# Will this change to a Trainium2 kernel pass its check?

The kernel runs 3 model parts in a row (gemma, jetmoe, whisper) on the 8 cores of one Trainium2 chip. It is written with Tile and Bass and kept as a source tree under src/, which a build step joins into one file. The check builds it, runs it in the instruction-level simulator with the race detector on, and compares the outputs with a reference. The source before the change passes.

## The change

~~~diff
--- a/src/common/plan.py
+++ b/src/common/plan.py
@@ -116,7 +116,7 @@
         "gathered": (1, 2, 3, 4, 5, 7),
         "dense": (1, 2, 3, 6),
         "cut": ({"vector": 0, "scalar": 1}, {"vector": 2, "scalar": 3}, {"vector": 4}, {"scalar": 5}),
-        "turned": ((6, 7), (6, 7), (6, 7), (6, 7)),
+        "turned": ((6, 7), (0, 1), (6, 7), (6, 7)),
         "sums": ({"vector": 0, "scalar": 1}, {"vector": 2, "scalar": 3}, {"vector": 2}, {"scalar": 3}),
     },
     "whisper": {
--- a/src/gemma/loads.py
+++ b/src/gemma/loads.py
@@ -42,8 +42,7 @@
     k.map.free(f"w{g}")
     for name in ("w_gate", "w_up"):
         k.w_all[name, g] = k.map.tile(f"w{g}", f"{name}{g}", [P, 16, 384])
-    loads = [main_rows(k, name, g, 4) for name in ("w_gate", "w_up")]
-    k.stream.section(f"gemma_gate_up{g}", loads, after=after, window=[(0, 4)])
+    k.stream.section(f"gemma_gate_up{g}", [main_rows(k, name, g, 8) for name in ("w_gate", "w_up")], after=after)
 def load_down(k, region, count, old=None):
     k.map.free(old or region)
     rows = k.ins["w_down"].rearrange("(n i p) c -> n p i c", p=P, i=2)
--- a/src/gemma/oproj.py
+++ b/src/gemma/oproj.py
@@ -14,9 +14,8 @@
     nc = k.nc
     y = k.map.bank("y", [P, COLS], turn=t)
     pairs = [(k.mixT[t][:, i // 2, i % 2, :], k.wo[:, i, :]) for i in range(16)]
-    yield from accumulate_in_steps(nc, y[:], pairs, (7, 15))
+    yield from accumulate_in_steps(nc, y[:], pairs, (7,))
     square_sum(nc, y[:], k.mine[t][:, 0:1], k.junk[:], ROOT_D)
-    yield
     nc.vector.tensor_tensor(out=k.yg[t][:], in0=y[:], in1=k.g_a2[:], op=ALU.mult)
 def scale(k, t, n):
     i, ones = 2 * "yxz".index(n), k.const.ones[landed_rows(t), 0:1]
@@ -24,7 +23,6 @@
 def residual(k, t):
     r = scale(k, t, "y")
     scaled_sum(k.nc, k.x1[:, t, :], k.yg[t][:], r, k.xs[:, t, :])
-    yield
     square_sum(k.nc, k.x1[:, t, :], k.mine[t][:, 1:2], k.junk[:], ROOT_D)
 def mlp_input(k, t):
     nc, x1 = k.nc, k.x1[:, t, :]
--- a/src/gemma/order_attention.py
+++ b/src/gemma/order_attention.py
@@ -80,33 +80,30 @@
     run(k.a3, 1)
     run(a2)
 def output(k):
-    o0, o1, o2, k.o3 = (output_projection(k, t) for t in range(NT))
-    r0, r1, *k.residuals = (residual(k, t) for t in range(NT))
+    o0, o1, o2, o3 = (output_projection(k, t) for t in range(NT))
     run(o0, 1)
     run(k.a3, 1)
-    run(o0, 2)
+    run(o0)
     run(k.a3)
+    run(o1, 1)
     share(k, 0, "y")
-    run(o0)
-    run(o1, 3)
+    run(o1)
+    run(o2, 1)
+    share(k, 1, "y")
+    k.warm(5, 5)
+    residual(k, 0)
+    run(o2)
+    mlp_input(k, 0)
     k.warm(3, 5)
-    share(k, 1, "y")
-    run(o1)
-    run(r0, 1)
-    run(o2, 1)
-    mlp_input(k, 0)
-    run(r0)
-    run(o2, 2)
-    k.warm(2, 5)
+    residual(k, 1)
+    k.warm(5, 5)
     share(k, 2, "y")
-    run(r1, 1)
-    run(o2)
-    run(k.o3, 1)
+    run(o3, 1)
+    share(k, 0, "x")
     mlp_input(k, 1)
     load_gate_up(k, 1, k.last_x1T)
-    run(r1)
-    share(k, 0, "x")
-    run(k.o3, 2)
+    run(o3)
+    k.warm(4, 5)
 def attention_half(k):
     for part in (begin, project, attention, output):
         part(k)
--- a/src/gemma/order_mlp.py
+++ b/src/gemma/order_mlp.py
@@ -3,26 +3,23 @@
 from src.gemma.down import down, output_columns
 from src.gemma.loads import load_down, load_gate_up
 from src.gemma.mlp import gate_up, gate_up_pipeline, send_hidden
-from src.gemma.oproj import mlp_input, mlp_scale, share
+from src.gemma.oproj import mlp_input, mlp_scale, residual, share
 from src.gemma.plan import place_hidden
 def first_units(k):
     k.hid = {}
     place_hidden(k, range(3))
     s0, s1, s2, s3 = (mlp_scale(k, t) for t in range(NT))
     u0, u1, u2, u3 = (gate_up(k, 0, t, t) for t in range(NT))
-    r2, r3 = k.residuals
+    share(k, 3, "y")
+    share(k, 1, "x")
     run(u0, 1)
-    share(k, 3, "y")
-    run(k.o3)
-    share(k, 1, "x")
-    run(r2, 1)
+    residual(k, 2)
     run(u0, 1)
+    share(k, 2, "x")
     mlp_input(k, 2)
-    run(r2)
     run(s0, 1)
     run(u0, 1)
-    share(k, 2, "x")
-    run(r3)
+    residual(k, 3)
     run(s0)
     run(u0)
     run(u1, 2)
--- a/src/jetmoe/combine.py
+++ b/src/jetmoe/combine.py
@@ -48,9 +48,10 @@
 def copy_sums(k, g):
     for cols, ob, name in sum_places(k, g):
         copy(k.nc, DVE if name == "vector" else ACT, k.near[in_batch(g)[0]][0:OWN, 0, cols], ob)
-def sum_batch(k, i):
+def sum_batch(k, i, dummies=0):
     for g in BATCHES[i]:
         start_sums(k, g)
+    k.warm(dummies, k.map.banks("turned")[0][0])
     k.arrivals[i].wait()
     for g in BATCHES[i]:
         finish_sums(k, g)
--- a/src/jetmoe/down.py
+++ b/src/jetmoe/down.py
@@ -58,6 +58,8 @@
         nc.tensor.wait_ge(p.sent, TB)
     elif TURN_BANKS[g] == TURN_BANKS[g - 1]:
         nc.tensor.wait_ge(p.rows[g - 1], 2)
+    elif g == 1:
+        nc.tensor.wait_ge(p.cut[0], len(CUT_BANKS[0]))
     for u, b in enumerate(TURN_BANKS[g]):
         tb = k.bank[b][:].bitcast(BF16)
         for a in range(n):
@@ -77,8 +79,8 @@
     b = k.bank
     done = {
         (p.sent, TB): [k.s_send, k.hs_all, k.wsd],
-        (p.rows[0], 2): [k.y_send[0], b[0], b[1]],
-        (p.rows[1], 2): [k.y_send[1], b[2], b[3], b[6], b[7], k.yw, k.const.ident],
+        (p.rows[0], 2): [k.y_send[0], b[6], b[7]],
+        (p.rows[1], 2): [k.y_send[1], b[0], b[1], b[2], b[3], k.yw, k.const.ident],
         (p.full[1], 1): [b[4], b[5], k.hid, *piece_slots(k, 0, FIRST)],
     }
     with critical(k, "down", done):
@@ -94,6 +96,7 @@
         for name in ("vector", "scalar"):
             for g in (0, 1):
                 cut_windows(k, p, g, name)
+            for g in (0, 1):
                 copy_rows(k, p, g, name)
         k.nc.gpsimd.wait_ge(p.freed, SEND_BEHIND)
 def last_rows_section(k, p, beside):
--- a/src/jetmoe/order.py
+++ b/src/jetmoe/order.py
@@ -100,6 +100,7 @@
     k.arrivals = [send_rows(k, i) for i in range(LAST)]
 def last_rows(k, beside):
     last_rows_section(k, k.p, beside)
+    k.warm(9, 0)
     k.map.free(*(f"slot{i}" for i in range(RING)), "routed")
     k.arrivals.append(send_rows(k, LAST))
 def collect_first(k):
--- a/src/jetmoe/routed.py
+++ b/src/jetmoe/routed.py
@@ -43,18 +43,22 @@
             p.signal(mm, *sems, *self.blocks.used(j * NF + f))
         assert not before
 FIRST_ROWS = ((1, 2, 3), (4, 5, 0), (6, 7))
+def blocks_of(b):
+    return range(PER_BANK * b, min(PER_BANK * (b + 1), NF))
+def other_rows(first):
+    order = [(j, f) for j in range(first, ND - 2) for f in range(NF)]
+    return order + [(j, f) for b in range(N_BANKS) for j in range(ND - 2, ND) for f in blocks_of(b)]
 def gate_projection(k, p):
     wait = k.nc.tensor.wait_ge
-    groups = [[f for b in banks for f in range(PER_BANK * b, min(PER_BANK * b + PER_BANK, NF))] for banks in FIRST_ROWS]
-    order = [(j, f) for group in groups for j in range(2) for f in group]
-    order += [(j, f) for j in range(2, ND) for f in range(NF)]
+    groups = [[f for b in banks for f in blocks_of(b)] for banks in FIRST_ROWS]
+    order = [(j, f) for group in groups for j in range(2) for f in group] + other_rows(2)
     def finish_shared():
         shared_turn(k, TB - 1, k.hs_last, p)
         wait(p.blocks, ND - 1 - BLOCKS_BEFORE)
     Projection(k, p, 0).run(order, {(0, groups[1][0]): finish_shared, (0, groups[2][0]): lambda: wait(p.tile3, 4)})
 def gate_banks():
     for b in range(N_BANKS):
-        yield b, slice(PER_BANK * b, min(PER_BANK * (b + 1), NF))
+        yield b, slice(blocks_of(b).start, blocks_of(b).stop)
 def activate_gate(k, p):
     for b, fs in gate_banks():
         src, dst = SUMS.of_bank(k.bank[b], fs.stop - fs.start), k.sg[:, fs, :]
@@ -81,6 +85,6 @@
     slots = k.ring.holding(N_PIECES, 2 * N_PIECES)
     done = {(p.started, 1): [k.hid, *k.bank, *slots], (p.upped, N_BANKS): [k.sg, k.hT]}
     with critical(k, "up", done):
-        Projection(k, p, 1).run([(j, f) for j in range(ND) for f in range(NF)], freed_by_act)
+        Projection(k, p, 1).run(other_rows(0), freed_by_act)
         multiply_up(k, p)
 
--- a/src/schedule.py
+++ b/src/schedule.py
@@ -91,9 +91,9 @@
     load_first(w)
     w.warm = Warm(w, j.warm.zeros)
     before_x(w)
-    spread_vectors(w, [j.bank[b] for b in j.map.banks("turned")[1]])
+    spread_vectors(w, [j.bank[b] for b in j.map.banks("turned")[0]])
     for i in range(LAST):
-        sum_batch(j, i)
+        sum_batch(j, i, dummies=8 if i == 0 else 0)
         hand_on(j, i)
     last_rows(j, second_loads(w))
     load_third(w)
--- a/src/whisper/order.py
+++ b/src/whisper/order.py
@@ -32,7 +32,7 @@
 def first_norm(k, meanwhile):
     ln1_normalize(k)
     k.bg.run("T00 T01")
-    k.warm(3, 4)
+    k.warm(5, 4)
     ln1_transpose(k)
     out = residual_columns(k)
     project_qkv(k, 0)
~~~

## Review

This read opens src/jetmoe/down.py to learn what the semaphores p.cut, p.rows and p.sent guard in the turns of the down section.

~~~text
$ cat -n src/jetmoe/down.py | sed -n '1,80p'
1	import concourse.bass as bass
2	from src.common.matmul import copy
3	from src.common.steps import critical, step
4	from src.common.types import ACT, BF16, DVE, N_CORES, P, ts
5	from src.jetmoe.config import (
6	    COMPLETE, CUT_BANKS, DOWN, DOWN_BANKS, GROUPS, LAST, NF, N_BANKS, N_GROUPS, N_PIECES, PER_BANK, SEND_BEHIND, SUMS, TB,
7	    TURN_BANKS, WIN, in_batch,
8	)
9	from src.jetmoe.routed import slots_matmul
10	from src.jetmoe.shared import shared_down_products, take_shared_rows
11	def down_place(blk):
12	    return next((b, blk - first) for b, (first, n) in enumerate(DOWN_BANKS) if first <= blk < first + n)
13	def down_matmul(k, w, fb, blk):
14	    b, slot = down_place(blk)
15	    return slots_matmul(
16	        k, SUMS.one(k.bank[b:], slot), w, k.hid[:, fb, :],
17	        first=fb == 0, start=fb == 0 and slot == 0, stop=fb == NF - 1,
18	    )
19	def down_order(n):
20	    _, rows, col, cols = DOWN[n]
21	    groups = [GROUPS[g] for g in range(N_GROUPS) if COMPLETE[g] == n]
22	    spans = [range(first - col, first - col + count) for first, count in groups] or [range(cols)]
23	    return [(a, c) for span in spans for a in range(rows) for c in span]
24	def see_hidden(k, p, banks):
25	    if banks > p.seen:
26	        k.nc.tensor.wait_ge(p.upped, banks)
27	        p.seen = banks
28	def down_pieces(k, p, pieces):
29	    for n in pieces:
30	        row, _, col, cols = DOWN[n]
31	        piece = k.ring.take(k.nc.tensor, 2 * N_PIECES + n)
32	        order = down_order(n)
33	        ends = {sum(GROUPS[g]) - 1: p.full[g] for g in range(N_GROUPS) if COMPLETE[g] == n}
34	        for a, c in order:
35	            fb, blk = row + a, col + c
36	            need = max(down_place(blk)[0], fb // PER_BANK) + 1
37	            see_hidden(k, p, need)
38	            mm = down_matmul(k, piece[:, ts(a * cols + c, P)], fb, blk)
39	            sems = [ends[blk]] if fb == NF - 1 and blk in ends else []
40	            p.signal(mm, *(sems + [p.freed] * ((a, c) == order[-1])))
41	def cut_windows(k, p, g, name):
42	    if name not in CUT_BANKS[g]:
43	        return
44	    nc, b = k.nc, CUT_BANKS[g][name]
45	    at, n = DOWN_BANKS[b]
46	    getattr(nc, name).wait_ge(p.full[g], 1)
47	    sums = SUMS.of_bank(k.bank[b], n)
48	    for c in range(N_CORES):
49	        src = sums[:, :, bass.ds(k.start_of[c], WIN)].rearrange("p a (u r) -> p a u r", u=2)
50	        dst = k.yw[:, at : at + n, :, c, :]
51	        last = nc.vector.tensor_copy(dst, src) if name == "vector" else nc.scalar.copy(dst, src)
52	    last.then_inc(p.cut[g], 1)
53	def turn_windows(k, p, g):
54	    nc, ident = k.nc, k.const.ident
55	    first, n = GROUPS[g]
56	    nc.tensor.wait_ge(p.cut[g], len(CUT_BANKS[g]))
57	    if g == 0:
58	        nc.tensor.wait_ge(p.sent, TB)
59	    elif TURN_BANKS[g] == TURN_BANKS[g - 1]:
60	        nc.tensor.wait_ge(p.rows[g - 1], 2)
61	    for u, b in enumerate(TURN_BANKS[g]):
62	        tb = k.bank[b][:].bitcast(BF16)
63	        for a in range(n):
64	            mm = nc.tensor.transpose(tb[:, ts(a, P)], k.yw[:, first + a, u].rearrange("p s r -> p (s r)"), ident[:])
65	            p.signal(mm, *[p.turned[g]] * (a == n - 1))
66	def copy_rows(k, p, g, name):
67	    u, width = ("vector", "scalar").index(name), GROUPS[g][1] * P
68	    i, at = in_batch(g)
69	    src, dst = k.bank[TURN_BANKS[g][u]][:].bitcast(BF16)[:, 0:width], k.y_send[i][:, u, at : at + width]
70	    step(getattr(k.nc, name), [(p.turned[g], u + 1)], lambda: copy(k.nc, (DVE, ACT)[u], dst, src), p.rows[g])
71	FIRST = COMPLETE[1] + 1
72	SHARED_BEHIND = {n: n - 1 for n in range(1, TB + 1)}
73	TURN_BEHIND = COMPLETE[0] + 2
74	def piece_slots(k, first, end):
75	    return k.ring.holding(2 * N_PIECES + first, 2 * N_PIECES + end)
76	def down_section(k, p):
77	    b = k.bank
78	    done = {
79	        (p.sent, TB): [k.s_send, k.hs_all, k.wsd],
80	        (p.rows[0], 2): [k.y_send[0], b[0], b[1]],
~~~

The lines show cut_windows, which raises p.cut, at lines 41 to 52, turn_windows at 53 to 65 and copy_rows at 66 to 70; down_section was cut off at line 80. This read asks what order the tensor, vector and scalar engines follow in down_section and in last_rows_section.

~~~text
$ cat -n src/jetmoe/down.py | sed -n '76,140p'
76	def down_section(k, p):
77	    b = k.bank
78	    done = {
79	        (p.sent, TB): [k.s_send, k.hs_all, k.wsd],
80	        (p.rows[0], 2): [k.y_send[0], b[0], b[1]],
81	        (p.rows[1], 2): [k.y_send[1], b[2], b[3], b[6], b[7], k.yw, k.const.ident],
82	        (p.full[1], 1): [b[4], b[5], k.hid, *piece_slots(k, 0, FIRST)],
83	    }
84	    with critical(k, "down", done):
85	        for n in range(FIRST):
86	            down_pieces(k, p, [n])
87	            if n in SHARED_BEHIND:
88	                see_hidden(k, p, N_BANKS)
89	                shared_down_products(k, p, SHARED_BEHIND[n])
90	            if n == TURN_BEHIND:
91	                turn_windows(k, p, 0)
92	        turn_windows(k, p, 1)
93	        take_shared_rows(k, p)
94	        for name in ("vector", "scalar"):
95	            for g in (0, 1):
96	                cut_windows(k, p, g, name)
97	                copy_rows(k, p, g, name)
98	        k.nc.gpsimd.wait_ge(p.freed, SEND_BEHIND)
99	def last_rows_section(k, p, beside):
100	    b = k.bank
101	    loads, queue = k.stream.listed(beside)
102	    done = loads | {
103	        (p.rows[3], 2): [k.y_send[LAST], k.yw, k.const.ident, b[6], b[7]],
104	        (p.full[3], 1): [k.hid, *piece_slots(k, FIRST, len(DOWN))],
105	        (p.cut[2], 1): [b[4]],
106	        (p.cut[3], 1): [b[5]],
107	    }
108	    with critical(k, "last_rows", done):
109	        down_pieces(k, p, range(FIRST, len(DOWN)))
110	        k.nc.sync.wait_ge(p.freed, 2 * N_PIECES + FIRST + 1)
111	        k.stream.issue(queue, ())
112	        k.warm(4, TURN_BANKS[2][0])
113	        for g in (2, 3):
114	            turn_windows(k, p, g)
115	        for name in ("vector", "scalar"):
116	            for g in (2, 3):
117	                cut_windows(k, p, g, name)
118	            for g in (2, 3):
119	                copy_rows(k, p, g, name)
~~~

The earlier lines gave turn_windows its waits on p.cut, p.sent and p.rows. This read asks what GROUPS, COMPLETE, DOWN_BANKS, CUT_BANKS, TURN_BANKS and BATCHES hold in src/jetmoe/config.py.

~~~text
$ cat -n src/jetmoe/config.py | sed -n '1,80p'
1	from src.common.matmul import Accumulators
2	from src.common.plan import BANKS
3	from src.common.types import EIGHT, N_CORES, P
4	T = 512
5	TB = T // P
6	D = 2048
7	ND = D // P
8	E = 8
9	F = 2816
10	NF = F // P
11	FS = 1408
12	FSL = FS // N_CORES
13	FSA, FSB = P, FSL - P
14	FSJ = FSL // 16
15	DSL = D // N_CORES
16	OWN = T // N_CORES
17	QOWN = OWN // TB
18	EPS = 1e-5
19	CAP = 168
20	WIN = 32
21	STRIDE = 170
22	PER_BANK = 3
23	SUMS = Accumulators(PER_BANK, CAP, STRIDE)
24	N_BANKS = 8
25	UNIT = 2048
26	PIECE = 2 * UNIT
27	N_PIECES = ND * F // PIECE
28	BLOCKS_PER_PIECE = PIECE // P
29	RING = 11
30	EARLY = 5
31	BLOCKS_BEFORE = 11
32	GROUPS = ((0, 6), (6, 4), (10, 3), (13, 3))
33	N_GROUPS = len(GROUPS)
34	DOWN_BANKS = ((0, 3), (3, 3), (6, 2), (8, 2), (10, 3), (13, 3))
35	CUT_BANKS, TURN_BANKS, SUM_BANKS = (BANKS["jetmoe"][name] for name in ("cut", "turned", "sums"))
36	BATCHES = ((0,), (1,), (2, 3))
37	LAST = 2
38	IN_SBUF = (2, 4, 8)
39	DOWN = (
40	    [(r, 2, 0, 16) for r in range(0, 10, 2)]
41	    + [(r, 4, 0, 6) for r in range(10, 22, 4)]
42	    + [(r, 6, 6, 4) for r in range(10, 22, 6)]
43	    + [(r, 4, 10, 6) for r in range(10, 22, 4)]
44	)
45	COMPLETE = (7, 9, 12, 12)
46	SEND_BEHIND = 2 * N_PIECES + COMPLETE[1]
47	def input_shard_spec():
48	    return {
49	        "w_gate": (EIGHT, None, None),
50	        "w_up": (EIGHT, None, None),
51	        "w_down": (EIGHT, None, None),
52	        "w_sg": (None, EIGHT),
53	        "w_su": (None, EIGHT),
54	        "w_sd": (None, EIGHT),
55	    }
56	def batch_columns(i):
57	    first, (last, n) = GROUPS[BATCHES[i][0]][0], GROUPS[BATCHES[i][-1]]
58	    return slice(first * P, (last + n) * P)
59	def batch_width(i):
60	    return batch_columns(i).stop - batch_columns(i).start
61	def in_batch(g):
62	    i = next(i for i, groups in enumerate(BATCHES) if g in groups)
63	    return i, GROUPS[g][0] * P - batch_columns(i).start
~~~

The lines show that down_section runs both turns after piece 9 and that last_rows_section declares banks 6 and 7 at line 103. This read asks how Projection in src/jetmoe/routed.py takes pieces, signals them freed and sets start, stop and bank semaphores.

~~~text
$ cat -n src/jetmoe/routed.py | sed -n '1,80p'
1	from src.common.ring import Blocks, Signals
2	from src.common.steps import critical, step
3	from src.common.types import AF, ALU, P
4	from src.jetmoe.config import (
5	    BLOCKS_BEFORE, BLOCKS_PER_PIECE, ND, NF, N_BANKS, N_GROUPS, N_PIECES, PER_BANK, SUMS, TB,
6	)
7	from src.jetmoe.dispatch import evacuate_gathered
8	from src.jetmoe.shared import shared_activate, shared_turn
9	class Pipeline:
10	    def __init__(self, k):
11	        for name in ("started", "tile3", "blocks", "gated", "upped", "filled", "summed", "sent"):
12	            setattr(self, name, k.sems.one(name))
13	        for name in ("full", "cut", "turned", "rows"):
14	            setattr(self, name, k.sems.many(name, N_GROUPS))
15	        self.freed = k.ring.freed
16	        self.seen = 0
17	        self.signal = Signals()
18	def slots_matmul(k, out, lhsT, rhs, first, **how):
19	    if first:
20	        return k.nc.tensor.matmul(out, lhsT, rhs, skip_group_check=True, **how)
21	    reg = k.shape_reg
22	    return k.nc.tensor.matmul(
23	        out.shape_from_register(reg), lhsT, rhs.shape_from_register(reg), skip_group_check=True, **how
24	    )
25	class Projection:
26	    def __init__(self, k, p, phase):
27	        self.k, self.p, self.phase = k, p, phase
28	        self.blocks = Blocks(k.ring, k.nc.tensor, phase * N_PIECES, N_PIECES, BLOCKS_PER_PIECE)
29	    def run(self, order, before=()):
30	        k, p, phase = self.k, self.p, self.phase
31	        before = dict(before)
32	        for j, f in order:
33	            w = self.blocks.at(j * NF + f, P)
34	            before.pop((j, f), lambda: None)()
35	            b, slot = divmod(f, PER_BANK)
36	            mm = slots_matmul(
37	                k, SUMS.one(k.bank, f), w, k.hT[:, j, :],
38	                first=j == 0, start=j == 0 and slot == 0, stop=j == ND - 1,
39	            )
40	            sems = [p.started] if (phase, j, f) == (1, 0, 0) else []
41	            if j == ND - 1 and (slot == PER_BANK - 1 or f == NF - 1):
42	                sems.append(p.filled)
43	            p.signal(mm, *sems, *self.blocks.used(j * NF + f))
44	        assert not before
45	FIRST_ROWS = ((1, 2, 3), (4, 5, 0), (6, 7))
46	def gate_projection(k, p):
47	    wait = k.nc.tensor.wait_ge
48	    groups = [[f for b in banks for f in range(PER_BANK * b, min(PER_BANK * b + PER_BANK, NF))] for banks in FIRST_ROWS]
49	    order = [(j, f) for group in groups for j in range(2) for f in group]
50	    order += [(j, f) for j in range(2, ND) for f in range(NF)]
51	    def finish_shared():
52	        shared_turn(k, TB - 1, k.hs_last, p)
53	        wait(p.blocks, ND - 1 - BLOCKS_BEFORE)
54	    Projection(k, p, 0).run(order, {(0, groups[1][0]): finish_shared, (0, groups[2][0]): lambda: wait(p.tile3, 4)})
55	def gate_banks():
56	    for b in range(N_BANKS):
57	        yield b, slice(PER_BANK * b, min(PER_BANK * (b + 1), NF))
58	def activate_gate(k, p):
59	    for b, fs in gate_banks():
60	        src, dst = SUMS.of_bank(k.bank[b], fs.stop - fs.start), k.sg[:, fs, :]
61	        step(k.nc.scalar, [(p.filled, b + 1)], lambda: k.nc.scalar.activation(dst, src, AF.Silu), p.gated)
62	def multiply_up(k, p):
63	    for b, fs in gate_banks():
64	        src, dst, sg = SUMS.of_bank(k.bank[b], fs.stop - fs.start), k.hid[:, fs, :], k.sg[:, fs, :]
65	        waits = [(p.filled, N_BANKS + b + 1)]
66	        step(k.nc.vector, waits, lambda: k.nc.vector.tensor_tensor(dst, src, sg, ALU.mult), p.upped)
67	def gate_section(k, p):
68	    nc = k.nc
69	    slots = k.ring.holding(0, N_PIECES)
70	    used = [k.hsT, k.hs_last, k.sg_last, k.rstd, k.const.ident, k.sg, k.hT, k.gT, k.slot_rstd, *k.bank]
71	    with critical(k, "gate", {(p.tile3, 4): used + slots}):
72	        k.shape_reg = nc.tensor.shape_register(0)
73	        nc.tensor.move_shape([k.shape_reg], [[(1, k.n_slots)]])
74	        shared_activate(k, TB - 1, p)
75	        evacuate_gathered(k, range(BLOCKS_BEFORE, ND - 1), signal=p.blocks)
76	        gate_projection(k, p)
77	        activate_gate(k, p)
78	def up_section(k, p):
79	    wait = k.nc.tensor.wait_ge
80	    freed_by_act = {(0, PER_BANK * b): lambda b=b: wait(p.gated, b + 1) for b in range(N_BANKS)}
~~~

The block counter comes from src/common/ring.py, which routed.py imports. This read asks whether taking and freeing of pieces depends on the order in which blocks are used.

~~~text
$ cat -n src/common/ring.py | sed -n '1,75p'
1	from dataclasses import dataclass
2	@dataclass
3	class Feed:
4	    ring: "Ring"
5	    first: int
6	    sources: list
7	    window: int = None
8	    def listed(self):
9	        return self.ring.holding(self.first, self.first + len(self.sources))
10	    def load(self, sync):
11	        ring = self.ring
12	        for i, (src, shape) in enumerate(self.sources, self.first):
13	            if i >= ring.count:
14	                sync.wait_ge(ring.freed, i - ring.count + 1)
15	            if self.window and i >= self.window:
16	                ring.take(sync, i - self.window)
17	            size = 1
18	            for extent in shape:
19	                size *= extent
20	            dst = ring.slots[i % ring.count][:, 0:size]
21	            if len(shape) == 2:
22	                dst = dst.rearrange("p (a d) -> p a d", a=shape[0])
23	            sync.dma_start(out=dst, in_=src).then_inc(ring.fed[i % ring.count], 16)
24	class Ring:
25	    def __init__(self, sems, count):
26	        self.count, self.slots = count, []
27	        self.fed = sems.many("fed", count)
28	        self.freed = sems.one("freed")
29	    def holding(self, first, end):
30	        return [self.slots[i % self.count] for i in range(first, min(end, first + self.count))]
31	    def feed(self, first, sources, window=None):
32	        return Feed(self, first, sources, window)
33	    def take(self, engine, i):
34	        engine.wait_ge(self.fed[i % self.count], 16 * (i // self.count + 1))
35	        return self.slots[i % self.count]
36	class Signals:
37	    def __init__(self):
38	        self.owed = []
39	    def __call__(self, instruction, *sems):
40	        queue = [*self.owed, *sems]
41	        if queue:
42	            instruction.then_inc(queue[0], 1)
43	        self.owed = queue[1:]
44	class Blocks:
45	    def __init__(self, ring, engine, first, count, per_piece):
46	        self.ring, self.engine, self.first, self.per_piece = ring, engine, first, per_piece
47	        self.left, self.pieces = [per_piece] * count, []
48	    def at(self, n, width):
49	        i, at = divmod(n, self.per_piece)
50	        while len(self.pieces) <= i:
51	            self.pieces.append(self.ring.take(self.engine, self.first + len(self.pieces)))
52	        return self.pieces[i][:, at * width : (at + 1) * width]
53	    def used(self, n):
54	        i = n // self.per_piece
55	        self.left[i] -= 1
56	        return [] if self.left[i] else [self.ring.freed]
~~~

The earlier lines showed sections built by critical with a table named done. This read asks what critical in src/common/steps.py does with that table, and what step waits and signals.

~~~text
$ cat -n src/common/steps.py | sed -n '1,80p'
1	from src.common.types import ALU, as_ap
2	def critical(k, name, done):
3	    return k.tc.tile_critical(name=name, done={key: [as_ap(tile) for tile in tiles] for key, tiles in done.items()})
4	def step(engine, waits, issue, raises=None):
5	    for sem, value in waits:
6	        engine.wait_ge(sem, value)
7	    done = issue()
8	    return done if raises is None else done.then_inc(raises, 1)
9	def gated(nc, func, out, gate, up, scale, scratch, sems=None):
10	    scaled, active, other = scratch
11	    pe, dve, act = sems or (None, None, None)
12	    def behind(*waits):
13	        return waits if sems else ()
14	    def multiply(waits, dst, a, b):
15	        step(nc.vector, waits, lambda: nc.vector.tensor_tensor(out=dst, in0=a, in1=b, op=ALU.mult), dve)
16	    multiply(behind((pe, 1)), scaled, gate, scale)
17	    step(nc.scalar, behind((dve, 1)), lambda: nc.scalar.activation(out=active, in_=scaled, func=func), act)
18	    multiply(behind((pe, 2)), other, up, scale)
19	    multiply(behind((act, 1), (dve, 2)), out, active, other)
~~~

The config lines pointed to BANKS in src/common/plan.py, and the bank tables stand near line 119. This read asks which banks each jetmoe and whisper name takes.

~~~text
$ cat -n src/common/plan.py | sed -n '81,150p'
81	BANKS = {
82	    "gemma": {
83	        "xT": (0, 1, 6),
84	        "k": 2,
85	        "v": 3,
86	        "q": (4, 5),
87	        "rot": 7,
88	        "scores": 6,
89	        "pT": 1,
90	        "mix": 7,
91	        "g_a2": 0,
92	        "g_m2": 2,
93	        "y": (2, 3),
94	        "row_y": 1,
95	        "row_x": 7,
96	        "row_z": 0,
97	        "sum_y": 0,
98	        "sum_x": 6,
99	        "sum_z": 0,
100	        "x1T": 0,
101	        "r2": 6,
102	        "w_gate": (4, 2),
103	        "w_up": (5, 3),
104	        "w_gate_section": (0, 2, 4),
105	        "w_up_section": (1, 3, 5),
106	        "y2": (6, 7),
107	    },
108	    "jetmoe": {
109	        "route": 5,
110	        "weigh": 4,
111	        "all": tuple(range(N_BANKS)),
112	        "x_turned": (6, 0),
113	        "shared": (0, 0, 6, 0),
114	        "shared_turned": (6, 7),
115	        "shared_rows": (6, 7),
116	        "gathered": (1, 2, 3, 4, 5, 7),
117	        "dense": (1, 2, 3, 6),
118	        "cut": ({"vector": 0, "scalar": 1}, {"vector": 2, "scalar": 3}, {"vector": 4}, {"scalar": 5}),
119	        "turned": ((6, 7), (6, 7), (6, 7), (6, 7)),
120	        "sums": ({"vector": 0, "scalar": 1}, {"vector": 2, "scalar": 3}, {"vector": 2}, {"scalar": 3}),
121	    },
122	    "whisper": {
123	        "hT": (7, 5),
124	        "x_own": 4,
125	        "qk": 6,
126	        "v": 7,
127	        "qkT": 5,
128	        "qkcT": 7,
129	        "self_scores": (6, 5, 7),
130	        "self_pT": 6,
131	        "self_mix": 5,
132	        "memT": (0, 1),
133	        "kv": (2, 3, 4),
134	        "kv_last": (6, 7),
135	        "columns": (5, 6),
136	        "gram": 7,
137	        "cq_rows": 0,
138	        "cq_gb": 5,
139	        "cq": 7,
140	        "cqT": 7,
141	        "cqcT": 5,
142	        "cross_scores": (0, 3),
143	        "cross_pT": (0, 1, 3, 4),
144	        "norm": 0,
145	        "cross_mix": (2, 5),
146	        "up_rows": (0, 1),
147	        "upgb": 4,
148	        "x2T": 7,
149	        "up": (0, 1, 2, 3, 4),
150	        "spread3": 6,
~~~

The critical helper passes each tile of its table through as_ap and hands the table to tile_critical, so its meaning was not shown in src. This grep asks where the docs explain tile_critical and the done argument.

~~~text
$ grep -rnE tile_critical docs
(library or docs, not printed)
~~~

The grep pointed to docs/trainium-docs/programming-models/02-tile.md lines 118 to 140 for critical sections. This read asks on what Tile makes a section wait and when tiles in the done table count as released.

~~~text
$ cat -n docs/trainium-docs/programming-models/02-tile.md | sed -n '70,149p'
(library or docs, not printed)
~~~

The change also reorders gemma's output step and its sharing of norms. This read asks how output_projection, residual, share and mlp_input in src/gemma/oproj.py take their banks and tiles.

~~~text
$ cat -n src/gemma/oproj.py | sed -n '1,75p'
1	from src.common.exchange import slots, stacked
2	from src.common.matmul import accumulate_in_steps, copy, evacuate_scaled, scaled_sum, turn
3	from src.common.norms import rsqrt_of_rows, share_as_rows, square_sum
4	from src.common.spread import diagonal, sum_rows
5	from src.common.types import ALU, BF16, DVE, N_CORES, P
6	from src.gemma.config import COLS, EPS, ROOT_D
7	def landed_rows(t):
8	    return slice(32 * t, 32 * t + 2 * N_CORES)
9	def share(k, t, n):
10	    i, block = "yxz".index(n), k.ex_out if n == "z" else k.ex
11	    rows, landing = k.row[n][32 * t : 32 * t + 2, :], k.rows[n][landed_rows(t), :]
12	    share_as_rows(k, block, "row_" + n, k.mine[t][:, i : i + 1], k.parts[n][t][:], rows, landing)
13	def output_projection(k, t):
14	    nc = k.nc
15	    y = k.map.bank("y", [P, COLS], turn=t)
16	    pairs = [(k.mixT[t][:, i // 2, i % 2, :], k.wo[:, i, :]) for i in range(16)]
17	    yield from accumulate_in_steps(nc, y[:], pairs, (7, 15))
18	    square_sum(nc, y[:], k.mine[t][:, 0:1], k.junk[:], ROOT_D)
19	    yield
20	    nc.vector.tensor_tensor(out=k.yg[t][:], in0=y[:], in1=k.g_a2[:], op=ALU.mult)
21	def scale(k, t, n):
22	    i, ones = 2 * "yxz".index(n), k.const.ones[landed_rows(t), 0:1]
23	    return rsqrt_of_rows(k, "sum_" + n, k.rows[n][landed_rows(t), :], ones, EPS, k.r[t][:, i : i + 2])
24	def residual(k, t):
25	    r = scale(k, t, "y")
26	    scaled_sum(k.nc, k.x1[:, t, :], k.yg[t][:], r, k.xs[:, t, :])
27	    yield
28	    square_sum(k.nc, k.x1[:, t, :], k.mine[t][:, 1:2], k.junk[:], ROOT_D)
29	def mlp_input(k, t):
30	    nc, x1 = k.nc, k.x1[:, t, :]
31	    main, rest = (x1[:, cols].rearrange("p (m j) -> p j m", j=2) for cols in (slice(0, 256), slice(256, 288)))
32	    ps = k.map.bank("x1T", [P, 4, P], BF16)
33	    turn(nc, k.const.ident, [(ps[:, j, :], main[:, j, :]) for j in range(2)])
34	    turn(nc, k.const.ident, [(ps[0:16, 2 + j, :], rest[:, j, :]) for j in range(2)])
35	    a, b = k.x1T[t]
36	    evacuate_scaled(nc, DVE, a[:], ps[:, 0:2, :], k.gm[:])
37	    landing = k.h_main[t][:].rearrange("p (R j) q -> p R j q", j=2)
38	    k.ex.everyone(landing, a[:], **slots(2)).wait()
39	    k.last_x1T = evacuate_scaled(nc, DVE, b[:], ps[0:16, 2:4, :], k.gr[:])
40	    k.ex.everyone(k.h_rest[t][:], b[:], **stacked(2)).wait()
41	def mlp_scale(k, t):
42	    diagonal(k, k.diag[:], scale(k, t, "x"))
43	    yield
44	    ps = k.map.bank("r2", [P, P])
45	    sum_rows(k, ps[:], k.diag[:])
46	    copy(k.nc, DVE, k.r2[:, t, :], ps[:])
~~~

The plan puts the shared rows on banks 6 and 7, and down.py imports their products and copies from src/jetmoe/shared.py. This read asks who raises p.sent and whether it covers the reads of those banks before turn_windows overwrites them.

~~~text
$ cat -n src/jetmoe/shared.py | sed -n '40,70p'
40	            k.hs_all[:, js, :], src, tracked=True, repeat="R (j i) f -> S (R i) j f", sizes={"j": js.stop - js.start}
41	        )
42	        for src, js in ((k.hsT[:, 0, :], slice(0, nj)), (k.hsT[0:FSB, 1, :], slice(nj, FSJ)))
43	    ]
44	def shared_down_place(k, b):
45	    banks = k.map.banks("shared_rows")
46	    return k.bank[banks[b % len(banks)]][:, 0:DSL]
47	def shared_down_products(k, p, b):
48	    if b > 1:
49	        k.nc.tensor.wait_ge(p.sent, b - 1)
50	    for j in range(FSJ):
51	        mm = k.nc.tensor.matmul(
52	            shared_down_place(k, b), k.hs_all[:, j, ts(b, P)], k.wsd[:, j, :], start=j == 0, stop=j == FSJ - 1,
53	        )
54	        p.signal(mm, *[p.summed] * (j == FSJ - 1))
55	def take_shared_rows(k, p):
56	    for b in range(TB):
57	        rows, place = k.s_send[:, b, :], shared_down_place(k, b)
58	        step(k.nc.scalar, [(p.summed, b + 1)], lambda: k.nc.scalar.copy(rows, place), p.sent)
59	def shared_rows_exchange(k):
60	    sx = k.sx[0:OWN, :].rearrange("m (r f) -> m r f", r=N_CORES)
61	    k.ex.everyone(sx, k.s_send[:], tracked=True, rearrange="R (S i) b f -> S (i b) R f").wait()
~~~

The look at 02-tile.md ended at line 149. This read asks what Tile orders when two sections share a semaphore.

~~~text
$ cat -n docs/trainium-docs/programming-models/02-tile.md | sed -n '149,180p'
(library or docs, not printed)
~~~

For sections with done=, 02-tile.md says that an increment on a listed semaphore is held until the count of the section before is complete (line 157), which does not apply to increments from other cores (line 174). The DMA size limit was not read.

## Verdict

1. Group 1's turn moves from banks 6, 7 to 0, 1. It was guarded by p.rows[0]; now by p.cut[0] at 2, after both readers of banks 0 and 1 (down.py 43-52, plan.py 118). Pieces 8 and 9 write blocks 6 to 9, in banks 2 and 3 (config.py 34, 42).
2. Early release of banks 6, 7 at p.rows[0]: shared rows are copied out before p.sent reaches TB (shared.py 55-58), and line 58 of down.py waits for that. Banks 0, 1 are released at p.rows[1].
3. Cuts before copies: full[1] comes from piece 9, before turn 0 on the tensor engine, so no cycle. Group 2 loses its wait for p.rows[1]; it turns into banks 6 and 7, which the table of down_section now lists at p.rows[0], a count that group 0's copies raise.
4. Row order 14, 15 by bank: piece 9 ends at block 319 = 14*22+11, used in bank 3, before piece 10 ends, so freed keeps its order (ring.py 13-14, 53-56). filled still rises bank by bank.
5. Gemma: each share follows its square_sum, each mlp_input its residual; split generators keep separate banks (plan.py 83-106).
6. With done=, Tile holds an increment on a listed semaphore until the count of the section before is complete, except increments from other cores (02-tile.md 157, 174).
7. The heaviest risk, step 1, closes. The size limit of the larger DMA pieces and the tiles ahead of w1 stay open, likely harmless.

Forecast: passes.

## The check

~~~text
tile_stack_gemma_jetmoe_whisper_b.py: 50 modules, 3280 lines
Relative error of output 0 in the simulator: 7.878e-03
Relative error of output 1 in the simulator: 8.922e-03
Relative error of output 2 in the simulator: 1.004e-02
1 passed
~~~

## What the pass rests on

The check passed with relative errors of 7.878e-03, 8.922e-03 and 1.004e-02. The likely weight lies on the release of banks 0, 1 and of 6, 7. This grep asks how feature_columns, the first writer of a released bank, orders its matmuls.

~~~text
$ grep -rnE '^.*\S.*$' src/common/spread.py
1:from src.common.matmul import accumulate, affine, copy, product
2:from src.common.types import ACT, ALU, DVE, P
3:def spread_row(k, out, row):
4:    return product(k.nc, out, k.const.ones[0:1, 0 : out.shape[0]], row)
5:def gather_columns(k, out, rows):
6:    n = rows.shape[0]
7:    return product(k.nc, out, rows, k.const.ident[0:n, 0:n])
8:def split(nc, hi, lo, value):
9:    nc.vector.tensor_copy(hi, value)
10:    nc.vector.tensor_tensor(out=lo, in0=value, in1=hi, op=ALU.subtract)
11:def diagonal(k, out, column):
12:    k.nc.vector.tensor_scalar_mul(out, k.const.ident32[:], column)
13:def sum_rows(k, out, values):
14:    return product(k.nc, out, k.const.ones32[:], values)
15:def feature_columns(k, rows, cols, ps):
16:    tiles = cols.shape[1]
17:    for a in range(tiles):
18:        gather_columns(k, ps[:, a, :], rows[:, a::tiles])
19:    return lambda: copy(k.nc, DVE, cols[:], ps[:])
20:class SplitSpread:
21:    def __init__(self, k, diag, out, bank):
22:        self.k, self.diag, self.out_tile, self.bank, self.ps = k, diag, out, bank, []
23:        self.n = diag.shape[0]
24:    def hi(self, c, col, engine=DVE):
25:        affine(self.k.nc, engine, self.diag[:, c, 0, :], self.k.const.ident[: self.n, : self.n], col)
26:    def lo(self, c, col):
27:        self.k.nc.vector.scalar_tensor_tensor(
28:            out=self.diag[:, c, 1, :], in0=self.k.const.ident[: self.n, : self.n], scalar=col,
29:            in1=self.diag[:, c, 0, :], op0=ALU.mult, op1=ALU.subtract,
30:        )
31:    def multiply(self, c):
32:        k = self.k
33:        self.ps.append(k.map.bank(self.bank, [P, self.n]))
34:        accumulate(k.nc, self.ps[c][:], [(k.const.ones[: self.n, :], self.diag[:, c, i, :]) for i in range(2)])
35:    def out(self, c):
36:        copy(self.k.nc, ACT, self.out_tile[:, c, :], self.ps[c][:])
~~~

The earlier lines did not show who prepares whisper's constants. This grep asks which engines write the constants and the registers in src/whisper/prologue.py, since such a write after the section could order the tensor engine anyway.

~~~text
$ grep -rnE '^.*\S.*$' src/whisper/prologue.py
1:import concourse.bass as bass
2:from src.common.constants import select
3:from src.common.matmul import copy, product, turn
4:from src.common.registers import by_core
5:from src.common.spread import feature_columns, gather_columns, spread_row
6:from src.common.types import ACT, ALU, AX, BF16, DVE, P, PE
7:from src.whisper.config import CW, EPS, HF, MASKED, NA, NB, NK, T, TC
8:def core_registers(k):
9:    values = dict(
10:        o_at=lambda r: 32 * (r % 2), c_at=lambda r: 128 - 128 * (r % 2), col0=lambda r: CW * r,
11:        k_at=lambda r: HF * (r % 2), t_at=lambda r: TC * (r % 2),
12:    )
13:    for name, value in by_core(k, PE, k.nc.tensor, values).items():
14:        setattr(k, name, value)
15:def constants(k):
16:    nc = k.nc
17:    nc.gpsimd.memset(k.mask[:], 0.0)
18:    select(nc, k.mask[:], ALU.is_ge, MASKED, 0, 1, -1)
19:    nc.vector.memset(k.second[:, 0:1], 0.0)
20:    nc.vector.memset(k.second[:, 1:2], 1.0)
21:    nc.vector.memset(k.eps[:], EPS)
22:    for t in (k.QA, k.QB, k.QC):
23:        nc.vector.memset(t[:], 0.0)
24:    with nc.allow_low_precision("sums of one 1 and zeros"):
25:        by_row = k.const.ident[:].rearrange("p (r s) -> p s r", s=16)
26:        nc.vector.tensor_reduce(out=k.every16[:], in_=by_row, axis=AX, op=ALU.add)
27:def clear_middle_head(k):
28:    for t in (k.kco, k.kcr):
29:        k.nc.gpsimd.memset(t[64:128, :], 0.0)
30:def row_tables(k):
31:    nc = k.nc
32:    nc.gpsimd.memset(k.sel[:], 1.0)
33:    nc.gpsimd.memset(k.tok[:], 0.0)
34:    nc.gpsimd.memset(k.tokC[:], 0.0)
35:    for j, n in enumerate((NA, NB)):
36:        select(nc, k.sel[:, j, 0:64], ALU.is_ge, 0.0, n - 1, -1, 0)
37:        select(nc, k.sel[:, j, 64:128], ALU.is_ge, 0.0, -n, 1, 0)
38:        cols = k.tok[:, j, 0:NA] if j == 0 else k.tok[:, j, NA:T]
39:        select(nc, cols, ALU.not_equal, 1.0, 0, 1, -1)
40:        select(nc, cols, ALU.not_equal, 1.0, -n, 1, -1)
(72 lines in all)
~~~

The start_sums lines read k.pair and k.sx on the tensor engine. This grep asks where k.pair, k.sx and k.weigh are made.

~~~text
$ grep -rnE 'k\.(pair|sx|weigh|rowsA|lnA|y_recv|s_send)\b' src
src/jetmoe/down.py:81:        (p.sent, TB): [k.s_send, k.hs_all, k.wsd],
src/jetmoe/overflow.py:91:    sx = k.sx[OWN:P, :]
src/jetmoe/overflow.py:93:    nc.vector.memset(k.weigh[:], 0.0)
src/jetmoe/route.py:22:    pool.tensor_tensor(k.pair[:], k.const.ident[:, 0:OWN], second[:], ALU.add)
src/jetmoe/shared.py:57:        rows, place = k.s_send[:, b, :], shared_down_place(k, b)
src/jetmoe/shared.py:60:    sx = k.sx[0:OWN, :].rearrange("m (r f) -> m r f", r=N_CORES)
src/jetmoe/shared.py:61:    k.ex.everyone(sx, k.s_send[:], tracked=True, rearrange="R (S i) b f -> S (i b) R f").wait()
src/jetmoe/plan.py:18:    k.pair = m.tile("early", "pair", [P, OWN])
src/jetmoe/plan.py:25:    k.weigh = m.tile("early", "weigh", [P, 2, OWN])
src/jetmoe/plan.py:39:    k.sx = m.tile("rows", "sx", [P, D])
src/jetmoe/plan.py:42:    k.s_send = m.tile("rows", "s_send", [P, TB, DSL])
src/jetmoe/plan.py:52:    k.y_recv = [m.tile("arrive", f"y_recv{i}", [P, 2, batch_width(i)]) for i in range(len(BATCHES))]
src/jetmoe/plan.py:67:    landing = [k.hs_all, k.sx[0:OWN, :], *k.y_recv, *k.near, *(far for fars in k.far for far in fars), *hand_over]
src/jetmoe/loads.py:22:            k.nc.gpsimd.dma_start(out=k.sx[OWN + b : P : TB, :], in_=k.x[b][ts(rank, QOWN), :])
src/jetmoe/combine.py:29:    turn_out(k, "weigh", ACT, k.weigh[:], [k.q[:, u].rearrange("p e r -> p (e r)") for u in range(2)])
src/jetmoe/combine.py:31:    return k.ex.everyone(k.y_recv[i][:], k.y_send[i][:], tracked=i == 0, **dealt(2))
src/jetmoe/combine.py:39:        sx = k.sx[:, at + cols.start : at + cols.stop]
src/jetmoe/combine.py:40:        k.nc.tensor.matmul(ob, k.pair[:], sx, start=True, stop=False, skip_group_check=True)
src/jetmoe/combine.py:42:    rows = k.y_recv[in_batch(g)[0]]
src/jetmoe/combine.py:46:                ob, k.weigh[:, u, :], rows[:, u, cols], start=False, stop=u == 1, skip_group_check=True
src/whisper/order.py:26:    feature_columns(k, k.rowsA, k.lnA, a[:, 0 : 2 * NK].rearrange("p (a n) -> p a n", n=2))()
src/whisper/plan.py:19:    k.rowsA = m.tile("load3", "rowsA", [2, D])
src/whisper/plan.py:22:    k.lnA = m.tile("keep", "lnA", [P, NK, 2], F32)
src/whisper/loads.py:4:    first = [(k.rowsA[n : n + 1], s) for n, s in enumerate(("g_a", "b_a"))]
src/whisper/loads.py:9:    groups = (([k.rowsA, k.b_qkv, k.b_ck], first), ([k.rowsB], norms), ([k.rowsO, k.b_cv, k.b_cq], rest))
src/whisper/layer_norm.py:25:        affine(k.nc, DVE if a < 6 else ACT, k.hT[:, a, :], places[a], k.lnA[:, a, 0:1], k.lnA[:, a, 1:2])
src/gemma/plan.py:45:    k.sx, k.sx_eps, k.ra = (m.tile("work", name, [P, NT], F32) for name in ("sx", "sx_eps", "ra"))
src/gemma/qkv.py:17:    square_sum(k.nc, k.x[t][:], k.sx[:, t : t + 1], k.junk_x[:], ROOT_D)
src/gemma/qkv.py:20:    k.nc.gpsimd.tensor_scalar_add(k.sx_eps[:, two], k.sx[:, two], EPS)
~~~

The greps and the diff show that feature_columns multiplies rowsA by the existing identity into bank 6, with no vector or scalar result of the section as an operand; the full list of prologue lines was not shown. The question is whether the check reports a race once the copies' count no longer releases banks 6 and 7.

The change releases banks 6 and 7 of the down section at p.rows[0] equal to 2, the count raised when the vector and scalar engines have copied group 0's turned rows out. If they are released at p.turned[0] equal to 2 instead, the transposes are covered but the copies are not. The tensor engine may then write feature_columns into bank 6 while copy_rows of group 0 on the vector engine still reads it, with nothing between them: a data race.

~~~diff
--- a/src/jetmoe/down.py
+++ b/src/jetmoe/down.py
@@ -79,7 +79,8 @@
     b = k.bank
     done = {
         (p.sent, TB): [k.s_send, k.hs_all, k.wsd],
-        (p.rows[0], 2): [k.y_send[0], b[6], b[7]],
+        (p.rows[0], 2): [k.y_send[0]],
+        (p.turned[0], 2): [b[6], b[7]],
         (p.rows[1], 2): [k.y_send[1], b[0], b[1], b[2], b[3], k.yw, k.const.ident],
         (p.full[1], 1): [b[4], b[5], k.hid, *piece_slots(k, 0, FIRST)],
     }
~~~

The build should succeed and the race detector should stop the run with a data race in PSUM bank 6 or 7, likely between a whisper matmul of the tensor engine and a copy of group 0 in src/jetmoe/down.py.

~~~text
tile_stack_gemma_jetmoe_whisper_b.py: 50 modules, 3281 lines
E   concourse.bass_interp.WorkerRaceCondition: Worker process crashed during simulation: 1 (exit code 1), 2 (exit code 1), 3 (exit code 1), 4 (exit code 1), 5 (exit code 1), 6 (exit code 1), 7 (exit code 1), 8 (exit code 1)
E   Worker 1 raised bass_rust.PsumBankConflict: PSUM bank conflict (core 0): PE WRITE(jetmoe_all_111_4092) and the earlier DVE READ(jetmoe_all_111_4092) both use PSUM bank 6, partitions 0-31, and nothing orders them: the earlier instruction is DVE instruction #288 and engine PE is only synchronized with DVE instructions through #287. Two engines may not access one 2048-byte PSUM bank within the same 32-partition quadrant at the same time, reads included and whether or not their bytes overlap (here partitions 0-127 on DVE and 0-127 on PE): the bank is one single-ported RAM per partition and the hardware does not arbitrate. On trn2 the NEFF runs to completion and NRT reports TRAINIUM_NC_ERROR_TYPE_PSUM_COLLISION (NRT_EXEC_COMPLETED_WITH_ERR, code 1004), a colliding read can return corrupted data and a colliding Activation or DVE write is mostly dropped; measured for every pairing of a PE write, an Activation read or write and a DVE read or write in one block, clean across quadrants and across banks. Order the two with a semaphore wait, or put them on different banks. (neuron-cc's sched
E   Prior Instruction I-6710 : DVE TensorCopy wait:S[collective_20_88]>=16 out=[dt.bfloat16@jetmoe_y_send0_6311_set:[[1536, 128], [1, 768]]] in=[dt.bfloat16@jetmoe_all_111_4092_set:[[1024, 128], [1, 768]]]  update:S[rows0]++1 layer=timed_kernel
E   Current Instruction I-7477 :  PE Matmult wait:S[turned0]>=2 out=[dt.float32@jetmoe_all_111_4092_set:[[512, 128], [1, 2]]] in=[dt.bfloat16@all_ident_543_set:[[128, 2], [1, 2]], dt.bfloat16@whisper_rowsA_6761_set:[[1280, 2], [10, 128]]] start_tensor_calc=True stop_tensor_calc=True tile_size=(32, 128) tile_position=(0, 0) ldweights=False  layer=timed_kernel
E   Prior READ AP: PhysicalAccessPattern(ap=[[1024, 128], [1, 768]], offset=0, dtype=dt.bfloat16, dynamic_ap_info=None, memref='jetmoe_all_111_4092', memsetref='jetmoe_all_111_4092_set', shape_register=None, bass_ap=None)
E   Current WRITE AP: PhysicalAccessPattern(ap=[[512, 128], [1, 2]], offset=0, dtype=dt.float32, dynamic_ap_info=None, memref='jetmoe_all_111_4092', memsetref='jetmoe_all_111_4092_set', shape_register=None, bass_ap=None)
E   Prior Instruction Traceback:
E     File "test_sim_stack_gemma_jetmoe_whisper_b.py", line 1161, in test_tile_stack_gemma_jetmoe_whisper_b
E       _rtest()
E     File "test_sim_stack_gemma_jetmoe_whisper_b.py", line 867, in test_tile_stack_gemma_jetmoe_whisper_b
E       _ret = tile_stack_gemma_jetmoe_whisper_b_kernel(tc, ins, outs)
E     File "src/main.py:17, in tile_stack_gemma_jetmoe_whisper_b_kernel
E       schedule__run_program(*layers)
E     File "src/schedule.py:124, in schedule__run_program
E       schedule__jetmoe_to_whisper(j, w)
E     File "src/schedule.py:89, in schedule__jetmoe_to_whisper
E       jetmoe_order__rows(j)
E     File "src/jetmoe/order.py:97, in jetmoe_order__rows
E       jetmoe_down__down_section(k, k.p)
E     File "src/jetmoe/down.py:101, in jetmoe_down__down_section
E       jetmoe_down__copy_rows(k, p, g, name)
E     File "src/jetmoe/down.py:72, in jetmoe_down__copy_rows
E       common_steps__step(getattr(k.nc, name), [(p.turned[g], u + 1)], lambda: common_matmul__copy(k.nc, (common_types__DVE, common_types__ACT)[u], dst, src), p.rows[g])
E     File "src/common/steps.py:7, in common_steps__step
E       done = issue()
E     File "src/jetmoe/down.py:72, in <lambda>
E       common_steps__step(getattr(k.nc, name), [(p.turned[g], u + 1)], lambda: common_matmul__copy(k.nc, (common_types__DVE, common_types__ACT)[u], dst, src), p.rows[g])
E     File "src/common/matmul.py:14, in common_matmul__copy
E       return nc.vector.tensor_copy(out, in_) if engine == common_types__DVE else nc.scalar.copy(out=out, in_=in_)
E   Current Instruction Traceback:
E     File "test_sim_stack_gemma_jetmoe_whisper_b.py", line 1161, in test_tile_stack_gemma_jetmoe_whisper_b
E       _rtest()
E     File "test_sim_stack_gemma_jetmoe_whisper_b.py", line 867, in test_tile_stack_gemma_jetmoe_whisper_b
E       _ret = tile_stack_gemma_jetmoe_whisper_b_kernel(tc, ins, outs)
E     File "src/main.py:17, in tile_stack_gemma_jetmoe_whisper_b_kernel
E       schedule__run_program(*layers)
E     File "src/schedule.py:124, in schedule__run_program
E       schedule__jetmoe_to_whisper(j, w)
E     File "src/schedule.py:94, in schedule__jetmoe_to_whisper
E       whisper_order__spread_vectors(w, [j.bank[b] for b in j.map.banks("turned")[0]])
...
E       return common_matmul__product(k.nc, out, rows, k.const.ident[0:n, 0:n])
E     File "src/common/matmul.py:12, in common_matmul__product
E       return nc.tensor.matmul(out, lhsT, rhs, start=True, stop=True, **how)
E   (The other workers' errors are in this exception's `raised`, and on stderr.)
1 failed
~~~

## Why

In `down_section` of `src/jetmoe/down.py`, group 1 now turns into banks 0 and 1, so group 0's `copy_rows` are the section's last readers of banks 6 and 7. The `done` table therefore lists these banks at `p.rows[0]` equal to 2, a count those copies raise. Listing them at `p.turned[0]` instead failed with `PsumBankConflict`: whisper's `rowsA` matmul wrote bank 6 with nothing ordering it after the vector engine's copy into `y_send0`. The runs do not isolate bank 7, the release of banks 0 and 1 at `p.rows[1]`, the projections' row order or gemma's reordering.

In these runs, releasing banks 6 and 7 at a count raised by the copies that last read them held, as in the source before, and releasing them at the transposes' count failed.

Read before the verdict: src/jetmoe/down.py:1-80, src/jetmoe/down.py:76-140, src/jetmoe/config.py:1-80, src/jetmoe/routed.py:1-80, src/common/ring.py:1-75, src/common/steps.py:1-80, src/common/plan.py:81-150, docs/trainium-docs/programming-models/02-tile.md:70-149, src/gemma/oproj.py:1-75, src/jetmoe/shared.py:40-70, docs/trainium-docs/programming-models/02-tile.md:149-180.
